# Will this change to a Trainium2 kernel pass its check?

The kernel runs 3 model parts in a row (whispd, granmoe, helium) on the 8 cores of one Trainium2 chip. It is written with Tile and Bass and kept as a source tree under src/, which a build step joins into one file. The check builds it, runs it in the instruction-level simulator with the race detector on, and compares the outputs with a reference. The source before the change passes.

## The change

~~~diff
--- a/src/granmoe/experts.py
+++ b/src/granmoe/experts.py
@@ -52,7 +52,6 @@
 def emit(k, index):
     order = tokens.ORDER
     products(k, 0, order, index)
-    fold.expert(k, 1, index)
     hidden(k, 0)
     for e in range(1, EXPERTS):
         products(k, e, order[:4], index)
--- a/src/granmoe/loads.py
+++ b/src/granmoe/loads.py
@@ -6,7 +6,7 @@
     gain = k.ins["granmoe_g_m"]
     rows = [(k.t.moe_gain_in[:, s : s + n], gain[f : f + 128 * n].rearrange("(p c) -> p c", c=n)) for s, f, n in BLOCKS]
     return rows + [(k.t.gates[:], k.ins["granmoe_gates"][:, :])]
-GATES = {"wu0.2": (("heads2", WITHIN), ("heads2.left", WITHIN)), "wu1.0": (("y0", ARRIVED),)}
+GATES = {"wg1.0": (("heads2", WITHIN), ("heads2.left", WITHIN)), "wd1.2": (("y0", ARRIVED),)}
 def block(slot):
     return slot // 2 * 2
 def weights(k):
--- a/src/schedule.py
+++ b/src/schedule.py
@@ -73,39 +73,35 @@
     source_tiles(k, index)
     out_proj.project(k, "heads", index, "wo", t.mix_all)
 def source_tiles(k, index):
-    for i in range(1, 4):
-        cross_kv.turned(k, i + 1, index)
-        cross_kv.lifted(k, i + 1)
+    for i in range(1, 6):
+        if i < 5:
+            cross_kv.turned(k, i + 1, index)
+            cross_kv.lifted(k, i + 1)
         if i > 1:
             cross_kv.product_keys(k, i, index)
             cross_kv.keys_copied(k, i)
         cross_kv.product_values(k, i, index)
         cross_kv.values_copied(k, i)
-    cross_kv.turned(k, 5, index)
-    cross_kv.lifted(k, 5)
-    cross_kv.piece(k, 0)
-    out_proj.seed_x(k, index)
-    cross_q.seed(k)
-    norms.other_gains(k)
+        if i == 2:
+            out_proj.seed_x(k, index)
+        if i == 3:
+            cross_kv.piece(k, 0)
+            cross_q.seed(k)
+            norms.other_gains(k)
+    cross_kv.piece(k, 1)
 def cross_attention(k, index):
     t = k.t
-    cross_kv.product_keys(k, 4, index)
-    cross_kv.product_values(k, 4, index)
-    cross_kv.product_keys(k, 5, index)
+    wait(k, k.pe, ("kv.keys", 12))
+    warm.spin(k, 24, bank=6)
     norms.before_cross(k)
-    cross_kv.keys_copied(k, 4)
-    cross_kv.keys_copied(k, 5)
-    cross_kv.values_copied(k, 4)
-    cross_kv.product_values(k, 5, index)
-    cross_kv.values_copied(k, 5)
     cross_q.emit(k, index)
-    cross_kv.piece(k, 1)
     cross_attn.emit(k, lambda: out_proj.seed_bias(k))
     cross_attn.finish(k)
     out_proj.gather(k, "heads2", t.mix_t2, t.mix_all2, ("cross.mix_t", 1))
     mlp.seed(k)
     warm.spin(k, 36, bank=3)
     granmoe_tokens.gain(k)
+    fold.expert(k, 0, index)
     consts.emit_folds(k)
     cache.rotation(k)
     out_proj.project(k, "heads2", index, "wco", t.mix_all2)
@@ -118,7 +114,7 @@
     tables.logs(k)
     mlp.down(k, index)
     handover.scatter(k)
-    fold.expert(k, 0, index)
+    fold.expert(k, 1, index)
     handover.emit(k)
 def granmoe(k, index):
     cache.zeros(k)
--- a/src/whispd/cross_kv.py
+++ b/src/whispd/cross_kv.py
@@ -9,7 +9,7 @@
 OWN = 6
 PIECES = ((0, 4), (4, 6))
 KEYS = (6, 0, 6, 5, 6, 5)
-VALUES = (0, 2, 3, 2, 7, 7)
+VALUES = (0, 2, 3, 2, 3, 2)
 def values(t, i):
     return t.values_c[:, i, 0 : HEADS * WIDE].rearrange("p (h e) -> p h e", h=HEADS)
 def turned(k, i, index):
@@ -34,7 +34,7 @@
     t, mem_t = k.t, k.t.mem_t[:, i % 2]
     if i == 0:
         need(k, k.pe, index, "wcv.0")
-    wait(k, k.pe, ("kv.vals", 5 if i == 5 else max(i - 1, 0)), ("kv.mem_t", 6 if i == 4 else i + 1))
+    wait(k, k.pe, ("kv.vals", max(i - 1, 0)), ("kv.mem_t", i + 1))
     chain(k.pe, k.ps[VALUES[i]][:, 0:192], [(mem_t[:, c, :], t.wcv[:, c, :]) for c in range(6)], opens=True).then_inc(k.sem("kv.pv"), 1)
 def keys_copied(k, i):
     wait(k, k.dve, ("kv.pk", i + 1), ("bias.dve", 2))
--- a/src/whispd/loads.py
+++ b/src/whispd/loads.py
@@ -1,5 +1,4 @@
-from src.common.exchange import WITHIN
-from src.common.stream import RING, Load
+from src.common.stream import Load
 from src.common.vectors import as_row, by_partition
 from src.whispd import config as c
 GAINS = {"g_a": c.GAIN_A, "b_a": c.BIAS_A, "g_c": c.GAIN_C, "b_c": c.BIAS_C, "g_m": c.GAIN_M, "b_m": c.BIAS_M}
@@ -20,18 +19,14 @@
     return [vector(k, v) for v in GROUPS[name]]
 def below_x(k):
     return [(k.t.x[96:97, i, :], as_row(k.ins["whispd_b_o"][:])) for i in range(2)]
-def _rows(k, dst, name, pieces=1, aheads=(), after=()):
+def _rows(k, dst, name, pieces=1):
     w, src, n = getattr(k.t, dst), k.ins["whispd_" + name].rearrange("(p c) n -> p c n", c=6), 6 // pieces
-    out = [Load(f"{dst}.{i}", w[:, n * i : n * i + n, :], src[:, n * i : n * i + n, :]) for i in range(pieces)]
-    for load, ahead in zip(out, aheads):
-        load.ahead = ahead
-    out[0].after = after
-    return out
+    return [Load(f"{dst}.{i}", w[:, n * i : n * i + n, :], src[:, n * i : n * i + n, :]) for i in range(pieces)]
 def weights(k):
     mem = k.ins["whispd_mem"].rearrange("(p i) d -> p i d", p=128)
     mem = [Load(f"mem.{a}", k.t.mem[:, a:b, :], mem[:, a:b, :]) for a, b in ((0, 1), (1, 3), (3, 6))]
     down = k.ins["whispd_w_down"].rearrange("(m p) n -> p m n", p=128)
-    down = [Load(f"wdown.{m}", k.t.wdown[:, m, :], down[:, m, :], ahead=3 if m < 3 else RING) for m in range(6)]
+    down = [Load(f"wdown.{m}", k.t.wdown[:, m, :], down[:, m, :]) for m in range(6)]
     return [
         Load("x", k.t.x[0:96], k.ins["whispd_x"].rearrange("(p r) d -> r p d", p=2)),
         mem[0],
@@ -43,9 +38,9 @@
         *_rows(k, "wv", "w_v"),
         mem[2],
         *_rows(k, "wo", "w_o", 6),
-        *_rows(k, "wcq", "w_cq", after=(("heads", WITHIN), ("heads.left", WITHIN))),
-        *_rows(k, "wco", "w_co", 6, (5,) * 6),
-        *_rows(k, "wup", "w_up", 6, (5, 5, 5, 5, 3, 3)),
+        *_rows(k, "wcq", "w_cq"),
+        *_rows(k, "wco", "w_co", 6),
+        *_rows(k, "wup", "w_up", 6),
         *down,
     ]
 
--- a/src/whispd/norms.py
+++ b/src/whispd/norms.py
@@ -28,7 +28,7 @@
     k.dve.wait_ge(k.sem("gains.dve"), 2)
     k.act.wait_ge(k.sem("gains.dve"), 2)
 def before_cross(k):
-    wait(k, k.pe, ("kv.vals", 4))
+    wait(k, k.pe, ("kv.vals", 6))
     prenorm.residual(k, "ln_c", residual(k, "heads"), _of(k, c.GAIN_C), _of(k, c.BIAS_C), 2, k.t.h_t[:, :, 0:96])
 def before_mlp(k):
     prenorm.residual(k, "ln_m", residual(k, "heads2"), _of(k, c.GAIN_M), _of(k, c.BIAS_M), 2, k.t.h_t[:, :, 0:96])
~~~

## Review

The diff reorders cross-key/value work in src/schedule.py, reassigns banks in VALUES of src/whispd/cross_kv.py and trims a wait in product_values. This look reads the whole of src/whispd/cross_kv.py: which counts guard each bank of KEYS and VALUES, and what does piece wait on?

~~~text
$ cat -n src/whispd/cross_kv.py | sed -n '1,75p'
1	from src.common import exchange
2	from src.common.matmul import chain
3	from src.common.order import wait
4	from src.common.stream import need
5	from src.common.transpose import turn
6	from src.whispd import biases
7	from src.whispd.config import E, HEADS, WIDE
8	from src.whispd.qkv import pair_and_third
9	OWN = 6
10	PIECES = ((0, 4), (4, 6))
11	KEYS = (6, 0, 6, 5, 6, 5)
12	VALUES = (0, 2, 3, 2, 7, 7)
13	def values(t, i):
14	    return t.values_c[:, i, 0 : HEADS * WIDE].rearrange("p (h e) -> p h e", h=HEADS)
15	def turned(k, i, index):
16	    t = k.t
17	    need(k, k.pe, index, f"mem.{(0, 1, 1, 3, 3, 3)[i]}")
18	    wait(k, k.pe, ("kv.mem_t", i))
19	    turn(k.pe, [(k.pb[7][:, c * 128 : c * 128 + 128], t.mem[:, i, c:768:6]) for c in range(6)], t.ident).then_inc(k.sem("kv.turned"), 1)
20	def lifted(k, i):
21	    t = k.t
22	    wait(k, k.act, ("kv.turned", i + 1), ("kv.pv", max(i - 1, 0)))
23	    k.act.copy(out=t.mem_t[:, i % 2], in_=k.pb[7][:, 0:768].rearrange("p (c r) -> p c r", c=6)).then_inc(k.sem("kv.mem_t"), 1)
24	def product_keys(k, i, index):
25	    t, ps, mem_t = k.t, k.ps[KEYS[i]], k.t.mem_t[:, i % 2]
26	    if i == 0:
27	        need(k, k.pe, index, "wck.0")
28	        wait(k, k.pe, ("bias.dve", 2))
29	    wait(k, k.pe, ("kv.keys", max(2 * i - 2, 0)), ("kv.mem_t", i + 1))
30	    for n, (out, cols) in enumerate(pair_and_third(ps, 128)):
31	        last = chain(k.pe, out, [(t.wck[:, c, cols], mem_t[:, c, :]) for c in range(6)], opens=n == 0)
32	    last.then_inc(k.sem("kv.pk"), 1)
33	def product_values(k, i, index):
34	    t, mem_t = k.t, k.t.mem_t[:, i % 2]
35	    if i == 0:
36	        need(k, k.pe, index, "wcv.0")
37	    wait(k, k.pe, ("kv.vals", 5 if i == 5 else max(i - 1, 0)), ("kv.mem_t", 6 if i == 4 else i + 1))
38	    chain(k.pe, k.ps[VALUES[i]][:, 0:192], [(mem_t[:, c, :], t.wcv[:, c, :]) for c in range(6)], opens=True).then_inc(k.sem("kv.pv"), 1)
39	def keys_copied(k, i):
40	    wait(k, k.dve, ("kv.pk", i + 1), ("bias.dve", 2))
41	    biases.keys_out(k, k.t.keys_c[0:E, i], k.ps[KEYS[i]], 0, 128, k.sem("kv.keys"))
42	def values_copied(k, i):
43	    wait(k, k.act, ("kv.pv", i + 1))
44	    by_head = k.ps[VALUES[i]][:, 0:192].rearrange("r (h e) -> r h e", h=HEADS)
45	    k.act.copy(out=values(k.t, i)[:, :, 0:E], in_=by_head).then_inc(k.sem("kv.vals"), 1)
46	def piece(k, n):
47	    t, (lo, hi) = k.t, PIECES[n]
48	    wait(k, k.pool, ("kv.keys", 2 * hi), ("kv.vals", hi))
49	    flat = lambda ap: ap.rearrange("p i h e -> p (i h e)")
50	    exchange.across_halves(k, f"kv.in{n}", [
51	        (flat(t.keys_c[0:E, OWN + lo : OWN + hi]), flat(t.keys_c[0:E, lo:hi])),
52	        tuple(t.values_c[:, a + lo : a + hi].rearrange("p i w -> p (i w)") for a in (OWN, 0)),
53	    ])
~~~

The lines show value products 4 and 5 moving from bank 7 to banks 3 and 2, and piece waiting on the pool engine for kv.keys and kv.vals. Following source_tiles and cross_attention of the diff into src/schedule.py: what order surrounds them on each side?

~~~text
$ cat -n src/schedule.py | sed -n '1,80p'
1	from src.common import consts, exchange, stream, tables, vectors, warm
2	from src.common.order import wait
3	from src.granmoe import combine, experts, fold
4	from src.granmoe import loads as granmoe_loads
5	from src.granmoe import tokens as granmoe_tokens
6	from src.helium import attend, cache, output
7	from src.helium import loads as helium_loads
8	from src.helium import qkv as helium_qkv
9	from src.helium import tokens as helium_tokens
10	from src.whispd import biases, cross_attn, cross_kv, cross_q, handover, loads, mlp, norms, out_proj, qkv, self_attn
11	NORM = 18
12	def emit(k):
13	    every = loads.weights(k) + granmoe_loads.weights(k) + helium_loads.caches(k) + helium_loads.weights(k)
14	    index = {load.name: i for i, load in enumerate(every)}
15	    enter(k, every)
16	    whispd(k, index)
17	    granmoe(k, index)
18	    helium(k, index)
19	    settle(k)
20	def enter(k, every):
21	    stream.issue(k, every, 0, 1)
22	    vectors.fetch(k, k.sp, "gain", loads.group(k, "gain"))
23	    stream.issue(k, every, 1)
24	    tables.logs(k)
25	    k.locate()
26	    vectors.fetch(k, k.pool, "keys", loads.group(k, "keys"))
27	    consts.emit(k)
28	    consts.below_keys(k, 0, 3)
29	    vectors.fetch(k, k.pool, "values", loads.group(k, "values"))
30	    vectors.fetch(k, k.pool, "out", loads.below_x(k))
31	    exchange.meet(k)
32	    for name in ("cross", "mlp"):
33	        vectors.fetch(k, k.pool, name, loads.group(k, name))
34	    vectors.fetch(k, k.pool, "granmoe", granmoe_loads.vectors(k))
35	    vectors.fetch(k, k.pool, "helium", helium_loads.vectors(k))
36	def whispd(k, index):
37	    self_attention(k, index)
38	    cross_attention(k, index)
39	    feed_forward(k, index)
40	def self_attention(k, index):
41	    t = k.t
42	    wait(k, k.pe, ("consts.pool", 1), ("consts.dve", 2))
43	    warm.spin(k, 30, bank=3)
44	    norms.statistics(k, index)
45	    norms.normalize(k)
46	    cross_kv.turned(k, 0, index)
47	    cross_kv.lifted(k, 0)
48	    norms.first_gains(k)
49	    qkv.seed(k)
50	    biases.keys(k)
51	    norms.turn_in(k)
52	    cross_kv.product_keys(k, 0, index)
53	    cross_kv.keys_copied(k, 0)
54	    consts.below_keys(k, 3, 8)
55	    cross_kv.product_values(k, 0, index)
56	    cross_kv.values_copied(k, 0)
57	    qkv.queries(k, index)
58	    qkv.keys(k, index)
59	    cross_kv.turned(k, 1, index)
60	    cross_kv.lifted(k, 1)
61	    self_attn.scores(k)
62	    self_attn.maxima(k)
63	    consts.below_keys(k, 8, 12)
64	    qkv.values(k, index)
65	    self_attn.rows(k)
66	    biases.values(k)
67	    self_attn.shift(k)
68	    self_attn.mix(k)
69	    cross_kv.product_keys(k, 1, index)
70	    self_attn.turned(k)
71	    cross_kv.keys_copied(k, 1)
72	    out_proj.gather(k, "heads", t.mix_t, t.mix_all, ("self.dve", 7))
73	    source_tiles(k, index)
74	    out_proj.project(k, "heads", index, "wo", t.mix_all)
75	def source_tiles(k, index):
76	    for i in range(1, 4):
77	        cross_kv.turned(k, i + 1, index)
78	        cross_kv.lifted(k, i + 1)
79	        if i > 1:
80	            cross_kv.product_keys(k, i, index)
~~~

Alongside the schedule, the moved seeds, warm spins and banks 2, 3, 5 and 6 of the diff need their other users. This look lists the PSUM bank uses over src: which lines name k.ps, k.pb, bank= or a seed function?

~~~text
$ grep -rnE 'k\.ps\[|k\.pb\[|bank=|def seed|BANK|\bps\[' src
src/schedule.py:43:    warm.spin(k, 30, bank=3)
src/schedule.py:107:    warm.spin(k, 36, bank=3)
src/schedule.py:113:    warm.spin(k, NORM, bank=3)
src/schedule.py:139:    warm.spin(k, 16, bank=4)
src/schedule.py:150:    warm.spin(k, 12, bank=7)
src/common/warm.py:1:def spin(k, count, bank=7):
src/common/warm.py:3:        k.pe.matmul(k.ps[bank][:, 0:128], lhsT=k.t.ident[:], rhs=k.t.ident[:], start=True, stop=True, skip_group_check=True)
src/common/prenorm.py:40:            dst = k.pb[bank + part]
src/common/prenorm.py:46:        src = k.pb[bank][:, c * rows : (c + 1) * rows]
src/common/prenorm.py:50:        src = k.pb[bank + 1][:, (c - 3) * rows : (c - 2) * rows]
src/whispd/cross_attn.py:15:    bank = k.ps[2 + n % RING]
src/whispd/cross_attn.py:32:    src = k.ps[4][E : E + 1, h * 96 : h * 96 + 96]
src/whispd/cross_attn.py:36:    k.act.copy(out=k.t.queries_c[E : E + 1, h, :], in_=k.ps[4][E : E + 1, h * 96 : h * 96 + 96]).then_inc(k.sem("cross.row"), 1)
src/whispd/cross_attn.py:39:    bank = k.ps[SHIFTED[u % 2]]
src/whispd/cross_attn.py:53:        last = chain(k.pe, k.ps[6][0:ROWS, h * WIDE : h * WIDE + WIDE], [(t.probs_c[:, h, i, :], values(t, i)[:, h, :])], opens=h == 0 and i == 0)
src/whispd/cross_attn.py:62:            warm.spin(k, 4, bank=6)
src/whispd/cross_attn.py:85:    mixed = k.ps[6][0:ROWS, 0 : HEADS * WIDE].rearrange("q (h e) -> q h e", h=HEADS)
src/whispd/cross_attn.py:88:    turn(k.pe, [(k.pb[2][0:32, j * 96 : j * 96 + 96], t.mixed[:, j:192:6]) for j in range(6)], t.ident).then_inc(k.sem("cross.turned"), 1)
src/whispd/cross_attn.py:90:    k.dve.tensor_copy(out=t.mix_t2[:], in_=k.pb[2][0:32, 0:576]).then_inc(k.sem("cross.mix_t"), 1)
src/whispd/cross_q.py:7:def seed(k):
src/whispd/cross_q.py:9:    for i, (out, cols) in enumerate(pair_and_third(k.ps[4], 96)):
src/whispd/cross_q.py:12:    t, ps = k.t, k.ps[4]
src/whispd/cross_q.py:21:    k.act.copy(out=t.queries_c[0:E, 0:3:2, :], in_=ps[0:E, 0:192].rearrange("e (h q) -> e h q", h=2)).then_inc(k.sem("cq.act"), 1)
src/whispd/cross_q.py:22:    k.act.copy(out=t.queries_c[0:E, 1, :], in_=ps[E : 2 * E, 0:96]).then_inc(k.sem("cq.act"), 1)
src/whispd/cross_kv.py:19:    turn(k.pe, [(k.pb[7][:, c * 128 : c * 128 + 128], t.mem[:, i, c:768:6]) for c in range(6)], t.ident).then_inc(k.sem("kv.turned"), 1)
src/whispd/cross_kv.py:23:    k.act.copy(out=t.mem_t[:, i % 2], in_=k.pb[7][:, 0:768].rearrange("p (c r) -> p c r", c=6)).then_inc(k.sem("kv.mem_t"), 1)
src/whispd/cross_kv.py:25:    t, ps, mem_t = k.t, k.ps[KEYS[i]], k.t.mem_t[:, i % 2]
src/whispd/cross_kv.py:38:    chain(k.pe, k.ps[VALUES[i]][:, 0:192], [(mem_t[:, c, :], t.wcv[:, c, :]) for c in range(6)], opens=True).then_inc(k.sem("kv.pv"), 1)
src/whispd/cross_kv.py:41:    biases.keys_out(k, k.t.keys_c[0:E, i], k.ps[KEYS[i]], 0, 128, k.sem("kv.keys"))
src/whispd/cross_kv.py:44:    by_head = k.ps[VALUES[i]][:, 0:192].rearrange("r (h e) -> r h e", h=HEADS)
src/whispd/handover.py:23:    warm.spin(k, 14, bank=4)
src/whispd/handover.py:27:        chain(k.pe, k.ps[2 + bank][0:OWN, 0 : hi - lo], [(t.fold24[:], t.slices[:, lo:hi])], opens=True).then_inc(k.sem("hand.pe"), 1)
src/whispd/handover.py:29:    k.act.copy(out=t.own[:, 0:512], in_=k.ps[2][0:OWN, :]).then_inc(k.sem("hand.act"), 1)
src/whispd/handover.py:31:    k.dve.tensor_copy(out=t.own[:, 512:768], in_=k.ps[3][0:OWN, 0:256]).then_inc(k.sem("hand.dve"), 1)
src/whispd/mlp.py:9:def seed(k):
src/whispd/mlp.py:14:        row(k.pe, k.ps[6 + bank][0:ROWS, 0 : hi - lo], t.quarter[0:1, 0:96], t.rows[0:1, B_DOWN + lo : B_DOWN + hi], opens=True)
src/whispd/mlp.py:16:    return k.ps[4 + m // 3][:, m % 3 * 96 : m % 3 * 96 + 96]
src/whispd/mlp.py:31:        k.act.activation(out=t.hid_t[:, 3 * i : 3 * i + 3, :], in_=k.ps[4 + i][:, 0:288].rearrange("f (m q) -> f m q", m=3), func=FN.Gelu_apprx_tanh).then_inc(k.sem("mlp.act"), 1)
src/whispd/mlp.py:35:        k.act.mul(k.t.quarter_x[:, lo:hi], k.ps[bank][0:ROWS, 0 : hi - lo], 0.25).then_inc(k.sem("mlp.quarter"), 1)
src/whispd/mlp.py:43:            last = chain(k.pe, k.ps[6 + bank][0:ROWS, 0 : hi - lo], [(t.hid_t[:, m, :], t.wdown[:, m, lo:hi])])
(113 lines in all)
~~~

The schedule up to line 80 shows gather of heads issued at line 72 ahead of source_tiles; the bank list was cut at 40 of 113 lines, so banks of out_proj stay open. Following across_halves of src/whispd/cross_kv.py and WITHIN of the diff: does src/common/exchange.py use counts or slots shared by piece and gather?

~~~text
$ cat -n src/common/exchange.py | sed -n '1,80p'
1	from src.common import routes
2	LANDED = 16
3	EACH = 8
4	WITHIN = 4 * EACH
5	ROOT = 0
6	def meet(k):
7	    k.pool.remote_sem_update_broadcast(k.sem("meet"), k.sem("meet.left"), replica_group_size=8)
8	def gather(k, name, out, src, pattern, **sizes):
9	    return k.pool.remote_dma_broadcast_einops(out, src, k.sem(name), k.sem(name + ".left"), repeat=pattern, sizes=sizes or None)
10	def scatter(k, name, out, src, pattern, **sizes):
11	    return k.pool.remote_dma_broadcast_einops(out, src, k.sem(name), k.sem(name + ".left"), rearrange=pattern, sizes=sizes or None)
12	def within_half(k, name, out_src):
13	    for arm, rank in routes.arms(k):
14	        for member in range(4):
15	            to = rank // 4 * 4 + member
16	            routes.send(k, arm, to, routes.engines(rank, to), *out_src(rank % 4, member), name)
17	def across_halves(k, name, moves):
18	    for arm, rank in routes.arms(k):
19	        for out, src in moves:
20	            routes.send(k, arm, rank ^ 4, routes.engines(rank, rank ^ 4), out, src, name)
21	def to_all(k, name, out_src_of_rank):
22	    for arm, rank in routes.arms(k):
23	        if move := out_src_of_rank(rank):
24	            for to in sorted(range(8), key=lambda to: to // 4 == rank // 4):
25	                routes.send(k, arm, to, routes.engines(rank, to), *move, name)
26	def to_root(k, name, out_src_of_rank):
27	    for arm, rank in routes.arms(k):
28	        if move := out_src_of_rank(rank):
29	            routes.send(k, arm, ROOT, routes.engines(rank, ROOT), *move, name)
30	def landed(k, engine, name, count=LANDED):
31	    engine.wait_ge(k.sem(name), count)
32	def left(k, engine, *sends):
33	    for name, count in sends:
34	        engine.wait_ge(k.sem(name + ".left"), count)
35	def at_root(k, *arrivals):
36	    for _, rank in routes.arms(k):
37	        if rank == ROOT:
38	            for name, count in arrivals:
39	                landed(k, k.pool, name, count)
40	def left_by_some(k, name, count, ranks):
41	    for _, rank in routes.arms(k):
42	        if rank in ranks:
43	            left(k, k.pool, (name, count))
44	def blank_elsewhere(k, *tensors):
45	    for _, rank in routes.arms(k):
46	        for i, tensor in enumerate(tensors if rank != ROOT else ()):
47	            k.pool.wait_ge(k.sem("blank"), i)
48	            k.pool.memset(tensor[:], 0.0).then_inc(k.sem("blank"), 1)
49	            k.pool.wait_ge(k.sem("blank"), i + 1)
~~~

The GATES and ahead= hunks of the diff change when stream loads go out. This look reads src/common/stream.py: what do ahead, after, RING and GATES decide, and which semaphore or buffer do they reuse?

~~~text
$ cat -n src/common/stream.py | sed -n '1,80p'
1	RING = 8
2	class Load:
3	    def __init__(self, name, dst, src, after=(), ahead=RING):
4	        self.name, self.dst, self.src, self.after, self.ahead = name, dst, src, after, ahead
5	def slot(k, i):
6	    return k.sem(f"stream.{i % RING}")
7	def complete(k, engine, i):
8	    engine.wait_ge(slot(k, i), 16 * (i // RING + 1))
9	def issue(k, loads, first=0, end=None):
10	    for i, load in list(enumerate(loads))[first:end]:
11	        for name, count in load.after:
12	            k.sp.wait_ge(k.sem(name), count)
13	        for before in sorted({i - load.ahead, i - RING}):
14	            if before >= 0:
15	                complete(k, k.sp, before)
16	        k.sp.dma_start(out=load.dst, in_=load.src).then_inc(slot(k, i), 16)
17	def need(k, engine, index, name):
18	    complete(k, engine, index[name])
~~~

The diff moves fold.expert between src/schedule.py and src/granmoe/experts.py. This look reads src/granmoe/fold.py: which tiles, semaphore counts and loads does expert(k, e, index) wait for, and does its order between calls matter?

~~~text
$ cat -n src/granmoe/fold.py | sed -n '1,60p'
1	from src.common.kinds import ADD, FN, MUL
2	from src.common.order import wait
3	from src.common.stream import need
4	from src.granmoe.loads import block
5	REPEAT = 6
6	def expert(k, e, index):
7	    t = k.t
8	    for m, w in enumerate(("wg", "wu")):
9	        rows = getattr(t, f"{w}{e}")
10	        need(k, k.act, index, f"{w}{e}.{block(REPEAT)}")
11	        need(k, k.dve, index, f"{w}{e}.{block(0)}")
12	        for c in (0, 1):
13	            n = 4 * e + 2 * m + c
14	            gain = lambda slot: t.moe_gain[:, slot : slot + 1]
15	            wait(k, k.act, ("moe.fd", max(n - 1, 0)), ("moe.gain", 1))
16	            k.act.activation(out=t.repeat[:, n % 2, :], in_=rows[:, REPEAT + c, :], func=FN.Copy, scale=gain(REPEAT + c)).then_inc(k.sem("moe.fa"), 1)
17	            wait(k, k.dve, ("moe.fa", n + 1), ("moe.gain", 1))
18	            k.dve.scalar_tensor_tensor(out=rows[:, c, :], in0=rows[:, c, :], scalar=gain(c), in1=t.repeat[:, n % 2, :], op0=MUL, op1=ADD).then_inc(k.sem("moe.fd"), 1)
~~~

Stream.py shows loads issued in order on SP, each waiting for its after counts and for the loads ahead and RING places before it; fold.expert numbers moe.fd by 4*e, so expert 0 ahead of 1 keeps the count order. Following GATES: what is the full src/granmoe/loads.py, and does expert 0's data come before gate wg1.0?

~~~text
$ cat -n src/granmoe/loads.py | sed -n '1,60p'
1	from src.common.exchange import WITHIN
2	from src.common.stream import Load
3	from src.granmoe.config import BLOCKS, EXPERTS
4	from src.whispd.handover import ARRIVED
5	def vectors(k):
6	    gain = k.ins["granmoe_g_m"]
7	    rows = [(k.t.moe_gain_in[:, s : s + n], gain[f : f + 128 * n].rearrange("(p c) -> p c", c=n)) for s, f, n in BLOCKS]
8	    return rows + [(k.t.gates[:], k.ins["granmoe_gates"][:, :])]
9	GATES = {"wu0.2": (("heads2", WITHIN), ("heads2.left", WITHIN)), "wu1.0": (("y0", ARRIVED),)}
10	def block(slot):
11	    return slot // 2 * 2
12	def weights(k):
13	    out = []
14	    for e in range(EXPERTS):
15	        for short, name in (("wg", "gate"), ("wu", "up")):
16	            src, dst = k.ins["granmoe_w_" + name], getattr(k.t, f"{short}{e}")
17	            for s, f, n in BLOCKS:
18	                rows = src[e, f : f + 128 * n, :].rearrange("(p c) n -> p c n", c=n)
19	                out += [Load(f"{short}{e}.{s + c}", dst[:, s + c : s + c + 2, :], rows[:, c : c + 2, :]) for c in range(0, n, 2)]
20	        rows, dst = k.ins["granmoe_w_down"][e].rearrange("(p c) n -> p c n", c=4), getattr(k.t, f"wd{e}")
21	        out += [Load(f"wd{e}.{c}", dst[:, c, :], rows[:, c, :]) for c in range(4)]
22	    for load in out:
23	        load.after = GATES.get(load.name, ())
24	    return out
~~~

The ungated loads can be early writes into shared SBUF, so besides the loads file the placement is needed. This look greps src for the tiles wcq, wg1, wup, wdown and the repeat tile: where are they allocated, and over whose memory?

~~~text
$ grep -rnE '"(wcq|wco|wup|wdown|wcv|wck|wg0|wg1|repeat|mem_t|mem|moe_gain|values_c|mix_all2|mix_all)"|wg\{|w\{|def (place|tile|alloc|after|over)|\.tile\(|alloc|offset' src
src/main.py:13:def tile_stack_whispd_granmoe_helium_kernel(tc, ins, outs):
src/schedule.py:111:    out_proj.project(k, "heads2", index, "wco", t.mix_all2)
src/common/arena.py:20:def place(nc, placings):
src/common/arena.py:23:        tensor = nc.alloc_sbuf_tensor_at(name, list(shape), dtype, offset=FIRST + REGIONS[region][0] + at)
src/common/context.py:13:            self._sems[name] = self.tc.alloc_semaphore(name, fresh=True)
src/whispd/plan.py:8:    ("mem", [128, 6, 768], BF16),
src/whispd/plan.py:9:    ("wck", [128, 6, 192], BF16),
src/whispd/plan.py:10:    ("wcv", [128, 6, 192], BF16),
src/whispd/plan.py:12:    ("wcq", [128, 6, 192], BF16),
src/whispd/plan.py:13:    ("wco", [128, 6, 768], BF16),
src/whispd/plan.py:14:    ("wup", [128, 6, 768], BF16),
src/whispd/plan.py:15:    ("wdown", [128, 6, 768], BF16),
src/whispd/plan.py:41:    ("mix_all", [128, 6, 96], BF16),
src/whispd/plan.py:44:    ("values_c", [128, 12, 208], BF16),
src/whispd/plan.py:45:    ("mem_t", [128, 2, 6, 128], BF16),
src/whispd/plan.py:47:    ("mix_all2", [128, 6, 96], BF16),
src/whispd/plan.py:60:assert OVER_END <= AT["values_c"]
src/whispd/plan.py:61:OVER_MEM, _ = lay("state", AT["mem_t"] + 1536, [("y0_rest", [64, 768], BF16)])
src/whispd/loads.py:38:        *_rows(k, "wck", "w_ck"),
src/whispd/loads.py:39:        *_rows(k, "wcv", "w_cv"),
src/whispd/loads.py:46:        *_rows(k, "wcq", "w_cq", after=(("heads", WITHIN), ("heads.left", WITHIN))),
src/whispd/loads.py:47:        *_rows(k, "wco", "w_co", 6, (5,) * 6),
src/whispd/loads.py:48:        *_rows(k, "wup", "w_up", 6, (5, 5, 5, 5, 3, 3)),
src/granmoe/plan.py:7:    ("moe_gain", [128, 8], F32),
src/granmoe/plan.py:28:FAR, FAR_END = lay("state", before.AT["values_c"], [
src/granmoe/plan.py:33:assert FAR_END <= before.AT["mem_t"] + 1536
src/granmoe/plan.py:34:FOLD, _ = lay("state", before.STATE_END, [("repeat", [128, 2, 512], BF16)])
src/build.py:89:            self.edits.append((n.lineno, n.col_offset, n.end_col_offset, new))
src/build.py:95:                self.edit(n.lineno, n.col_offset, n.id, new)
src/build.py:103:                        self.edits.append((a.lineno, a.col_offset, a.end_col_offset, f"{a.name} as {self.prefix}{short}"))
src/build.py:105:                        self.edits.append((a.lineno, a.col_offset, a.end_col_offset, f"{a.name}, {short} as {self.prefix}{short}"))
src/build.py:108:            self.edits.append((n.lineno, n.col_offset, n.end_col_offset, "global " + ", ".join(self.prefix + x for x in n.names)))
src/build.py:112:            self.edit(n.lineno, line.index(n.name.encode(), line.index(b"class " if isinstance(n, ast.ClassDef) else b"def ", n.col_offset) + 4), n.name, self.prefix + n.name)
src/build.py:181:    def place(name):
src/helium/loads.py:21:        dst = getattr(t, f"w{name}_h")[:].rearrange("p (h c) n -> p h c n", h=2)
src/helium/loads.py:25:            out.append(Load(f"w{name}_h.{i}", dst[:, h, c : c + n, :], src[:, h, c : c + n, :], READ_OUT))
~~~

Granmoe loads lines 14-23 list wg0, wu0, wd0, wg1, wu1, wd1, so expert 0 is now ungated and wu1, wd1.0 and wd1.1 no longer wait for y0; wg1 already stood ahead of that gate. Plan files place tensors by region: what does src/whispd/plan.py put in those regions?

~~~text
$ cat -n src/whispd/plan.py | sed -n '1,75p'
1	from src.common import plan as shared
2	from src.common.arena import lay
3	from src.common.kinds import BF16, F32
4	STREAM, _ = lay("stream", 0, [
5	    ("wq", [128, 6, 192], BF16),
6	    ("wk", [128, 6, 192], BF16),
7	    ("wv", [128, 6, 192], BF16),
8	    ("mem", [128, 6, 768], BF16),
9	    ("wck", [128, 6, 192], BF16),
10	    ("wcv", [128, 6, 192], BF16),
11	    ("wo", [128, 6, 768], BF16),
12	    ("wcq", [128, 6, 192], BF16),
13	    ("wco", [128, 6, 768], BF16),
14	    ("wup", [128, 6, 768], BF16),
15	    ("wdown", [128, 6, 768], BF16),
16	])
17	CONSTS, CONSTS_END = lay("consts", shared.END, [
18	    ("rows", [1, 3456], BF16),
19	    ("gains_in", [128, 36], BF16),
20	    ("gains", [128, 36], F32),
21	    ("k_bias", [128, 2, 3], F32),
22	    ("v_bias", [128, 2, 192], BF16),
23	])
24	STATE, STATE_END = lay("state", 0, [
25	    ("x", [97, 2, 768], BF16),
26	    ("xn", [96, 2, 768], BF16),
27	    ("h_t", [128, 6, 192], BF16),
28	    ("ln_stats", [96, 2, 2, 6], F32),
29	    ("ln_mean", [96, 2, 2], F32),
30	    ("ln_rstd", [96, 2], F32),
31	    ("ln_shift", [96, 1], F32),
32	    ("neg", [96, 3], BF16),
33	    ("neg9", [96, 9], F32),
34	    ("inverse", [96, 3], F32),
35	    ("queries", [128, 3, 96], BF16),
36	    ("keys", [128, 3, 192], BF16),
37	    ("values", [96, 2, 3, 65], BF16),
38	    ("probs", [96, 2, 288], BF16),
39	    ("mixed", [96, 192], BF16),
40	    ("mix_t", [32, 576], BF16),
41	    ("mix_all", [128, 6, 96], BF16),
42	    ("queries_c", [128, 3, 96], BF16),
43	    ("keys_c", [128, 12, 3, 128], BF16),
44	    ("values_c", [128, 12, 208], BF16),
45	    ("mem_t", [128, 2, 6, 128], BF16),
46	    ("mix_t2", [32, 576], BF16),
47	    ("mix_all2", [128, 6, 96], BF16),
48	    ("slices", [96, 768], BF16),
49	    ("y0", [128, 768], BF16),
50	])
51	AT = {name: at for name, _, _, _, at in STATE}
52	OVER_X, _ = lay("state", AT["x"], [("probs_c", [128, 3, 12, 96], BF16)])
53	OVER_PROBS, _ = lay("state", AT["x"], [("quarter_x", [96, 768], F32)])
54	OVER_KEYS, _ = lay("state", AT["keys_c"], [
55	    ("hid_t", [128, 6, 96], BF16),
56	    ("part", [96, 768], BF16),
57	])
58	OWN, OVER_END = lay("state", AT["keys_c"] + 7680, [("own", [24, 768], BF16)])
59	AT |= {name: at for name, _, _, _, at in OVER_KEYS}
60	assert OVER_END <= AT["values_c"]
61	OVER_MEM, _ = lay("state", AT["mem_t"] + 1536, [("y0_rest", [64, 768], BF16)])
62	PLACES = STREAM + CONSTS + STATE + OWN + OVER_MEM + OVER_X + OVER_PROBS + OVER_KEYS
~~~

Same question for the second layout file, named by the grep at lines 28 and 34: in src/granmoe/plan.py, where do wg0, wu0, wd0, wg1, wu1, wd1, the gain and repeat lie, and over which earlier tensors?

~~~text
$ cat -n src/granmoe/plan.py | sed -n '1,60p'
1	from src.common.arena import lay
2	from src.common.kinds import BF16, F32
3	from src.whispd import plan as before
4	EXPERTS, _ = lay("experts", 0, [(f"{n}{e}", [128, 4, 1024] if n == "wd" else [128, 8, 512], BF16) for e in range(4) for n in ("wg", "wu", "wd")])
5	CONSTS, CONSTS_END = lay("consts", before.CONSTS_END, [
6	    ("moe_gain_in", [128, 8], BF16),
7	    ("moe_gain", [128, 8], F32),
8	    ("gates", [128, 4], BF16),
9	    ("gated", [128, 4], F32),
10	    ("moe_squares", [128, 2], F32),
11	    ("moe_sum", [128, 1], F32),
12	    ("moe_rstd", [128, 1], F32),
13	])
14	LOW, LOW_END = lay("state", 0, [
15	    ("h_m", [128, 6, 128], BF16),
16	    ("eighth", [128, 1024], BF16),
17	    ("silu", [128, 2, 512], F32),
18	    ("hidden", [128, 2, 512], BF16),
19	    ("scratch", [128, 768], BF16),
20	])
21	assert LOW_END <= before.AT["keys_c"]
22	HIGH, HIGH_END = lay("state", before.AT["keys_c"], [
23	    ("hidden_t", [128, 2, 4, 128], BF16),
24	    ("part_m", [128, 1024], BF16),
25	    ("y1_own", [16, 1024], BF16),
26	])
27	assert HIGH_END <= before.AT["keys_c"] + 7680
28	FAR, FAR_END = lay("state", before.AT["values_c"], [
29	    ("y1_in", [128, 1024], BF16),
30	    ("y1", [128, 1024], BF16),
31	    ("x2_own", [3, 1024], BF16),
32	])
33	assert FAR_END <= before.AT["mem_t"] + 1536
34	FOLD, _ = lay("state", before.STATE_END, [("repeat", [128, 2, 512], BF16)])
35	PLACES = EXPERTS + CONSTS + LOW + HIGH + FAR + FOLD
~~~

Neither plan shows region bases, so overlap of the ungated experts stays open. Another hazard: seed_x now precedes product_keys(3), whose kv.keys wait of 4 had covered keys 1 in bank 0. Following seed_x: which banks does src/whispd/out_proj.py use, and what does it wait for?

~~~text
$ cat -n src/whispd/out_proj.py | sed -n '1,60p'
1	from src.common import exchange
2	from src.common.kinds import ds
3	from src.common.matmul import chain, row
4	from src.common.order import wait
5	from src.common.stream import need
6	from src.whispd.config import B_CO, ROWS
7	HALVES = ((0, 0, 512), (1, 512, 768))
8	def seed_x(k, index):
9	    need(k, k.pe, index, "x")
10	    wait(k, k.pe, ("vec.out", 32), ("consts.pool", 4), ("bias.dve", 3), ("kv.keys", 4))
11	    x = k.t.x[:].rearrange("q p d -> q (p d)")
12	    for bank, lo, hi in HALVES:
13	        chain(k.pe, k.ps[bank][0:ROWS, 0 : hi - lo], [(k.t.seat[:], x[:, ds(k.at.pe_half + lo, hi - lo)])], opens=True)
14	def seed_bias(k):
15	    wait(k, k.pe, ("vec.mlp", 80), ("ln_c.dve", 5), ("ln_c.act", 3))
16	    for bank, lo, hi in HALVES:
17	        row(k.pe, k.ps[bank][0:ROWS, 0 : hi - lo], k.t.ones[0:1, 0:96], k.t.rows[0:1, B_CO + lo : B_CO + hi])
18	def gather(k, name, src, out, after):
19	    wait(k, k.pool, after)
20	    exchange.within_half(k, name, lambda g, member: (out[32 * g : 32 * g + 32].rearrange("p j q -> p (j q)"), src[:]))
21	def project(k, name, index, weights, mixed):
22	    w = getattr(k.t, weights)
23	    for i in range(6):
24	        need(k, k.pe, index, f"{weights}.{i}")
25	    exchange.landed(k, k.pe, name, exchange.WITHIN)
26	    for bank, lo, hi in HALVES:
27	        chain(k.pe, k.ps[bank][0:ROWS, 0 : hi - lo], [(mixed[:, j, :], w[:, j, lo:hi]) for j in range(6)]).then_inc(k.sem(name + ".pe"), 1)
28	def residual(k, name):
29	    return [(k.ps[bank][0:ROWS, 0 : hi - lo], lo, [(name + ".pe", bank + 1)]) for bank, lo, hi in HALVES]
~~~

seed_x at line 10 itself waits kv.keys 4 and uses banks 0 and 1, which closes the bank 0 question. Still open: do the experts regions overlap stream or state tensors, who sets moe.gain, and which waits use moe.fd and moe.fa over all of src?

~~~text
$ grep -rnE 'REGIONS|^FIRST|^ *"?(stream|experts|state|consts|helium)"?[:=] ?[^ ]|lay\("(stream|experts)|moe\.(fd|fa|gain)|fold\.expert|READ_OUT =|ARRIVED =' src
src/schedule.py:121:    fold.expert(k, 0, index)
src/common/arena.py:5:FIRST, END = 16512, 229344
src/common/arena.py:6:REGIONS = {}
src/common/arena.py:9:    REGIONS[_name] = (_at, _size)
src/common/arena.py:18:    assert at <= REGIONS[region][1], (region, start, at)
src/common/arena.py:23:        tensor = nc.alloc_sbuf_tensor_at(name, list(shape), dtype, offset=FIRST + REGIONS[region][0] + at)
src/whispd/handover.py:8:ARRIVED = exchange.EACH * len(READERS)
src/whispd/plan.py:4:STREAM, _ = lay("stream", 0, [
src/granmoe/tokens.py:12:    k.dve.tensor_copy(out=k.t.moe_gain[:], in_=k.t.moe_gain_in[:]).then_inc(k.sem("moe.gain"), 1)
src/granmoe/tokens.py:22:    wait(k, k.dve, ("moe.turned", 1), ("moe.gain", 1))
src/granmoe/tokens.py:26:    wait(k, k.act, ("moe.turned", 2), ("moe.gain", 1))
src/granmoe/experts.py:18:            wait(k, k.pe, ("moe.fd", 4 * e + 4))
src/granmoe/experts.py:55:    fold.expert(k, 1, index)
src/granmoe/experts.py:61:            fold.expert(k, e + 1, index)
src/granmoe/plan.py:4:EXPERTS, _ = lay("experts", 0, [(f"{n}{e}", [128, 4, 1024] if n == "wd" else [128, 8, 512], BF16) for e in range(4) for n in ("wg", "wu", "wd")])
src/granmoe/fold.py:15:            wait(k, k.act, ("moe.fd", max(n - 1, 0)), ("moe.gain", 1))
src/granmoe/fold.py:16:            k.act.activation(out=t.repeat[:, n % 2, :], in_=rows[:, REPEAT + c, :], func=FN.Copy, scale=gain(REPEAT + c)).then_inc(k.sem("moe.fa"), 1)
src/granmoe/fold.py:17:            wait(k, k.dve, ("moe.fa", n + 1), ("moe.gain", 1))
src/granmoe/fold.py:18:            k.dve.scalar_tensor_tensor(out=rows[:, c, :], in0=rows[:, c, :], scalar=gain(c), in1=t.repeat[:, n % 2, :], op0=MUL, op1=ADD).then_inc(k.sem("moe.fd"), 1)
src/helium/plan.py:5:STREAM, _ = lay("stream", 0, [
src/helium/loads.py:2:READ_OUT = (("kv.pv", 6),)
~~~

The grep did not print region sizes, so overlap of regions stays open. It did show the helium loads' READ_OUT gate as kv.pv 6, which the change moves ahead of project(heads). The users of moe.fd are experts.py line 18 and fold.py lines 15 and 18. Does the changed kernel pass, with project's reads of wo covered by another gate?

## Verdict

1. The change runs source tiles 4 and 5 before project(heads), moves value products 4 and 5 to banks 3 and 2, ungates loads and folds experts earlier.
2. Banks: before value product i, cross_kv.py line 37 waits kv.vals i-1. Bank 3 then has copy 2 (count 3 for i=4) and bank 2 has copy 3 (count 4 for i=5). before_cross waits kv.vals 6. Closed for those copies.
3. mem_t: lifted(5) waits kv.pv 4, so the products of tile 3 are over; turned(5) waits kv.mem_t 5 before bank 7 is rewritten. seed_x waits kv.keys 4 itself, so the bank 0 copy of keys 1 is over.
4. piece(1) waits kv.keys 12 and kv.vals 6 on pool, issued before the heads2 gather; its producers stand ahead. No cycle is seen.
5. Fold: expert 0 then 1 keeps the 4*e numbering. Expert 0's loads precede gate wg1.0, and expert 1's wg and wu precede gate wd1.2, so neither fold waits on y0.
6. Weightiest: helium loads start after kv.pv 6, which no longer follows project(heads) and its reads of wo in the stream region. The in-order SP queue has already passed heads2.left at wg1.0 and y0 at wd1.2, likely later than those reads.
7. Open, weighed as likely harmless: the region bases in arena.py, helium's exact offsets, the bank 4 users before cross_q.seed.

Forecast: passes.

## The check

~~~text
tile_stack_whispd_granmoe_helium.py: 46 modules, 1621 lines
Relative error of output 0 in the simulator: 4.685e-03
Relative error of output 1 in the simulator: 5.063e-03
Relative error of output 2 in the simulator: 6.052e-03
1 passed
~~~

## What the pass rests on

The kernel passed, with all three outputs within error. The forecast left the helium loads over whispd's stream tensors argued only through the gates in src/granmoe/loads.py. The last grep showed READ_OUT in src/helium/loads.py: which loads carry it, and does any carry another wait?

~~~text
$ cat -n src/helium/loads.py | sed -n '1,45p'
1	from src.common.stream import Load
2	READ_OUT = (("kv.pv", 6),)
3	READ_OUT2 = (("cq.pe", 1), ("heads2.pe", 2))
4	def vectors(k):
5	    t = k.t
6	    rows = [(t.hel_gain_in[:].rearrange("p (h c) -> p h c", h=2), k.ins["helium_g_a"].rearrange("(h p c) -> p h c", h=2, c=8))]
7	    for out, name in ((t.cos_in, "cos"), (t.sin_in, "sin")):
8	        src = k.ins["helium_" + name].rearrange("o i -> i o")
9	        rows += [(out[odd:128:2, :], src) for odd in (0, 1)]
10	    return rows
11	def caches(k):
12	    out = []
13	    for name in ("k", "v"):
14	        src, dst = k.ins[f"helium_{name}_past"].rearrange("b o s e -> s (b o) e"), getattr(k.t, name + "_cache")
15	        out += [Load(f"{name}_cache.{n}", dst[:, 8 * n : 8 * n + 8, :], src[:, 8 * n : 8 * n + 8, :], READ_OUT) for n in range(3)]
16	    return out
17	def weights(k):
18	    t, out = k.t, []
19	    for name, pieces in (("q", 4), ("k", 2), ("v", 2)):
20	        src = k.ins["helium_w_" + name].rearrange("(h p c) n -> p h c n", h=2, c=8)
21	        dst = getattr(t, f"w{name}_h")[:].rearrange("p (h c) n -> p h c n", h=2)
22	        n = 16 // pieces
23	        for i in range(pieces):
24	            h, c = divmod(n * i, 8)
25	            out.append(Load(f"w{name}_h.{i}", dst[:, h, c : c + n, :], src[:, h, c : c + n, :], READ_OUT))
26	    after, src = (*READ_OUT2, ("x2", 16)), k.ins["helium_w_o"].rearrange("(j p) n -> p j n", p=128)
27	    out += [Load(f"woh.{i}", t.woh[:, 4 * i : 4 * i + 4, :], src[:, 4 * i : 4 * i + 4, :], after) for i in range(4)]
28	    return out
~~~

src/helium/plan.py is opened beside this one. The grep showed line 5 of src/helium/plan.py starting a list at offset 0 of the stream region: how many bytes does it cover, and does it reach wo and the later whispd weights?

~~~text
$ cat -n src/helium/plan.py | sed -n '1,50p'
1	from src.common.arena import lay
2	from src.common.kinds import BF16, F32
3	from src.granmoe import plan as before
4	from src.whispd import plan as whispd
5	STREAM, _ = lay("stream", 0, [
6	    ("wq_h", [128, 16, 256], BF16),
7	    ("wk_h", [128, 16, 128], BF16),
8	    ("wv_h", [128, 16, 128], BF16),
9	    ("k_cache", [128, 24, 128], BF16),
10	    ("v_cache", [128, 24, 128], BF16),
11	    ("woh", [128, 16, 256], BF16),
12	    ("keys_t", [128, 24, 130], BF16),
13	    ("q_sparse", [128, 1560], BF16),
14	    ("x2_in", [24, 1024], BF16),
15	    ("x2", [24, 1024], BF16),
16	    ("mix_ht", [128, 2, 24], BF16),
17	    ("mix_hall", [128, 16, 24], BF16),
18	    ("y_t", [128, 2, 24], BF16),
19	    ("y_own", [24, 256], BF16),
20	    ("y2", [24, 8, 256], BF16),
21	])
22	CONSTS, _ = lay("consts", before.CONSTS_END, [
23	    ("hel_gain_in", [128, 16], BF16),
24	    ("hel_gain", [128, 16], F32),
25	    ("cos_in", [128, 1], BF16),
26	    ("sin_in", [128, 1], BF16),
27	    ("turn_by", [128, 4], F32),
28	    ("turned_cos", [128, 128], BF16),
29	    ("turn_all", [128, 128], BF16),
30	])
31	LOW, LOW_END = lay("state", before.LOW_END, [
32	    ("h_h", [128, 16, 24], BF16),
33	    ("squares", [128, 192], BF16),
34	    ("hel_rstd", [128, 24], F32),
35	    ("qk_t", [128, 72], BF16),
36	    ("v_t", [128, 24], BF16),
37	    ("v_new", [24, 128], BF16),
38	    ("hel_max", [64, 1], F32),
39	    ("hel_sum", [64, 1], F32),
40	    ("weights", [64, 129], F32),
41	    ("shares", [64, 129], BF16),
42	    ("shares_t", [128, 24, 2], BF16),
43	    ("newest", [64, 24], BF16),
44	    ("newest_t", [24, 24, 2], BF16),
45	    ("ones_all", [128, 128], BF16),
46	])
47	assert LOW_END <= whispd.AT["keys_c"]
48	PLACES = STREAM + CONSTS + LOW
~~~

src/helium/plan.py settles tensors within a region, yet region bases were not printed by the earlier grep. This look reads src/common/arena.py: does each region begin where the previous one ends, so that experts and stream share no byte?

~~~text
$ cat -n src/common/arena.py | sed -n '1,30p'
1	import math
2	from types import SimpleNamespace
3	from concourse import mybir
4	from src.common.kinds import BF16, F32, width
5	FIRST, END = 16512, 229344
6	REGIONS = {}
7	_at = 0
8	for _name, _size in (("stream", 59904), ("experts", 98304), ("consts", 12800), ("state", 41824)):
9	    REGIONS[_name] = (_at, _size)
10	    _at += _size
11	assert FIRST + _at <= END, FIRST + _at
12	def lay(region, start, rows):
13	    out, at = [], start
14	    for name, shape, dtype in rows:
15	        size = math.prod(shape[1:]) * width(dtype)
16	        out.append((name, shape, dtype, region, at))
17	        at += -(-size // 32) * 32
18	    assert at <= REGIONS[region][1], (region, start, at)
19	    return out, at
20	def place(nc, placings):
21	    t = SimpleNamespace()
22	    for name, shape, dtype, region, at in placings:
23	        tensor = nc.alloc_sbuf_tensor_at(name, list(shape), dtype, offset=FIRST + REGIONS[region][0] + at)
24	        setattr(t, name, tensor)
25	    return t
26	def banks(psum):
27	    wide = psum[:, :].bitcast(BF16)
28	    f32 = [psum[:, 512 * b : 512 * (b + 1)] for b in range(8)]
29	    b16 = [wide[:, 1024 * b : 1024 * (b + 1)] for b in range(8)]
30	    return f32, b16
~~~

The caches carry the kv.pv 6 wait. From the sizes printed, wo spans stream bytes 20736 to 29952, while k_cache spans 16384 to 22528 and v_cache 22528 to 28672, so both overlap wo. Arena.py gives the regions disjoint ranges. Do the two SP gates in src/granmoe/loads.py carry the order between project(heads) and the cache loads?

In the changed schedule value product 5 precedes project(heads), so kv.pv 6 in READ_OUT no longer follows the reads of wo. The in-order SP queue must pass the heads2 gate at wg1.0 and the y0 gate at wd1.2 before it issues k_cache and v_cache, which overlap wo. Those arrivals likely follow project(heads). With GATES empty, SP waits only for earlier loads and kv.pv 6, so nothing orders the cache writes against the PE reads of wo; the race detector should report it.

~~~diff
--- a/src/granmoe/loads.py
+++ b/src/granmoe/loads.py
@@ -6,7 +6,7 @@
     gain = k.ins["granmoe_g_m"]
     rows = [(k.t.moe_gain_in[:, s : s + n], gain[f : f + 128 * n].rearrange("(p c) -> p c", c=n)) for s, f, n in BLOCKS]
     return rows + [(k.t.gates[:], k.ins["granmoe_gates"][:, :])]
-GATES = {"wg1.0": (("heads2", WITHIN), ("heads2.left", WITHIN)), "wd1.2": (("y0", ARRIVED),)}
+GATES = {}
 def block(slot):
     return slot // 2 * 2
 def weights(k):
~~~

Data race: the race detector stops the run with a RaceCondition between a DMA write of k_cache or v_cache and a PE read of a whispd stream weight, likely wo.

~~~text
tile_stack_whispd_granmoe_helium.py: 46 modules, 1621 lines
E   concourse.bass_interp.WorkerRaceCondition: Worker process crashed during simulation: 1 (exit code 1), 8 (exit code 1)
E   Worker 1 raised bass_rust.RaceCondition: Single-core race (core 0)
E   READ(timed_kernel/wo_111) without proper synchronization with prior op WRITE(timed_kernel/k_cache_186) that updates stream.4 to 176, but this READ only waited on stream.4 >= 32. The prior op is SDMA packets on HWDGE queue of SP (qSPDynamicHW) engines 0,1,2,3,4,5,6,7,8,9,10,11,12,13,14,15 (#86 on engine 0).
E   Prior Instruction I-387 :  SP DMACopy wait:S[stream.4]>=160 out=[dt.bfloat16@timed_kernel/k_cache_186_set+2048:[[3072, 128], [128, 8], [1, 128]]] in=[dt.bfloat16@helium_k_past_set+262144:[[128, 128], [16384, 8], [1, 128]]] queue=qSPDynamicHW mode=Copy oob_is_err=True cce_op=AluOpType.bypass single_packet=False ant_dge_precooked=True  update:S[stream.4]+=16 layer=timed_kernel
E   Current Instruction I-6618 :  PE Matmult wait:S[heads]>=32 out=[dt.float32@banks_set:[[4096, 96], [1, 512]]] in=[dt.bfloat16@timed_kernel/wo_111_set:[[4608, 128], [1, 512]], dt.bfloat16@timed_kernel/mix_all_137_set:[[576, 128], [1, 96]]] start_tensor_calc=False stop_tensor_calc=False tile_size=(128, 128) tile_position=(0, 0)  layer=timed_kernel
E   Prior WRITE AP: PhysicalAccessPattern(ap=[[3072, 128], [128, 8], [1, 128]], offset=2048, dtype=dt.bfloat16, dynamic_ap_info=None, memref='timed_kernel/k_cache_186', memsetref='timed_kernel/k_cache_186_set', shape_register=None, bass_ap=None)
E   Current READ AP: PhysicalAccessPattern(ap=[[4608, 128], [1, 512]], offset=0, dtype=dt.bfloat16, dynamic_ap_info=None, memref='timed_kernel/wo_111', memsetref='timed_kernel/wo_111_set', shape_register=None, bass_ap=None)
E   Shadow view of prior WRITE:504
E   Shadow view of current READ:521
E   Prior Instruction Traceback:
E     File "test_sim_stack_whispd_granmoe_helium.py", line 1161, in test_tile_stack_whispd_granmoe_helium
E       _rtest()
E     File "test_sim_stack_whispd_granmoe_helium.py", line 867, in test_tile_stack_whispd_granmoe_helium
E       _ret = tile_stack_whispd_granmoe_helium_kernel(tc, ins, outs)
E     File "src/main.py:19, in tile_stack_whispd_granmoe_helium_kernel
E       schedule__emit(k)
E     File "src/schedule.py:15, in schedule__emit
E       schedule__enter(k, every)
E     File "src/schedule.py:23, in schedule__enter
E       common_stream__issue(k, every, 1)
E     File "src/common/stream.py:16, in common_stream__issue
E       k.sp.dma_start(out=load.dst, in_=load.src).then_inc(common_stream__slot(k, i), 16)
E   Current Instruction Traceback:
E     File "test_sim_stack_whispd_granmoe_helium.py", line 1161, in test_tile_stack_whispd_granmoe_helium
E       _rtest()
E     File "test_sim_stack_whispd_granmoe_helium.py", line 867, in test_tile_stack_whispd_granmoe_helium
E       _ret = tile_stack_whispd_granmoe_helium_kernel(tc, ins, outs)
E     File "src/main.py:19, in tile_stack_whispd_granmoe_helium_kernel
E       schedule__emit(k)
E     File "src/schedule.py:16, in schedule__emit
E       schedule__whispd(k, index)
E     File "src/schedule.py:37, in schedule__whispd
E       schedule__self_attention(k, index)
E     File "src/schedule.py:74, in schedule__self_attention
E       whispd_out_proj__project(k, "heads", index, "wo", t.mix_all)
E     File "src/whispd/out_proj.py:27, in whispd_out_proj__project
E       common_matmul__chain(k.pe, k.ps[bank][0:whispd_config__ROWS, 0 : hi - lo], [(mixed[:, j, :], w[:, j, lo:hi]) for j in range(6)]).then_inc(k.sem(name + ".pe"), 1)
E     File "src/common/matmul.py:4, in common_matmul__chain
E       last = pe.matmul(out, lhsT=lhs_t, rhs=rhs, start=opens and i == 0, stop=i == len(pairs) - 1, skip_group_check=True)
E   caused by RuntimeError: in instruction I-6618: OpDebugInfo(OpDebugInfoData { op_name: None, tensorizer_id: None, filename: Some("tile_stack_whispd_granmoe_helium.py"), lineno: Some(225), bass_funcname: Some("common_matmul__chain"), kernel_name: Some("test_tile_stack_whispd_granmoe_helium:timed_kernel"), 
E   (The other workers' errors are in this exception's `raised`, and on stderr.)
1 failed
~~~

## Why

In the changed src/schedule.py, value product 5 precedes project(heads), so kv.pv 6, the wait src/helium/loads.py puts on the caches, no longer follows the PE reads of wo. k_cache and v_cache overlap wo. SP issues them after wg1.0 and wd1.2, where GATES in src/granmoe/loads.py waits for heads2, heads2.left and y0. With GATES empty, core 0 raised a RaceCondition: a project(heads) matmul read wo without synchronization with a k_cache write. Both gates went together, so the runs do not isolate which suffices; nor do they test the new banks or folds separately. In these runs, the wo reads held with heads2 and y0 waits ahead of the cache loads on SP, and raced in the changed order without them.

Read before the verdict: src/whispd/cross_kv.py:1-75, src/schedule.py:1-80, src/common/exchange.py:1-80, src/common/stream.py:1-80, src/granmoe/fold.py:1-60, src/granmoe/loads.py:1-60, src/whispd/plan.py:1-75, src/granmoe/plan.py:1-60, src/whispd/out_proj.py:1-60.
